# Will this change to a Trainium2 kernel pass its check?

The kernel runs 3 model parts in a row (bertl, olmo1, exaone) on the 8 cores of one Trainium2 chip. It is written with Tile and Bass and kept as a source tree under src/, which a build step joins into one file. The check builds it, runs it in the instruction-level simulator with the race detector on, and compares the outputs with a reference. The source before the change passes.

## The change

~~~diff
--- a/src/bertl/close.py
+++ b/src/bertl/close.py
@@ -1,7 +1,7 @@
 from src.bertl.config import A, B, EPS
 from src.common import rows
-from src.common.base import ALU, P
-from src.common.order import end
+from src.common.base import P
+from src.common.order import after, end
 def run(k, name, chunks):
     nc, t, g = k.nc, k.t, A if name == "A" else B
     ve, pe = k.ve[3], k.pe[3]
@@ -9,21 +9,20 @@
     z, y0, tmp = (t[f"b_{n}{name}"] for n in ("z", "y0", "st"))
     each = 8 // len(chunks)
     with k.section(f"b_close{name}") as ends:
+        rows.add_rows(k, bank, g.width, t[f"b_x1{name}"], t[f"b_bd{name}"])
         blocks = g.width // P
         for b in range(blocks):
             for r in range(8):
                 for q in range(g.parts):
                     c = q * blocks + b
                     src = t[chunks[c // each]][:].rearrange("p r (b c) -> p r b c", c=g.tok)
-                    ins = nc.tensor.matmul(bank[q * g.tok : (q + 1) * g.tok, b * P : (b + 1) * P], src[:, r, c % each, :], t["ident"][:], start=r == 0, stop=r == 7)
+                    ins = nc.tensor.matmul(bank[q * g.tok : (q + 1) * g.tok, b * P : (b + 1) * P], src[:, r, c % each, :], t["ident"][:], start=False, stop=r == 7, skip_group_check=True)
         pe.up(ins)
-        nc.vector.wait_ge(pe.sem, pe.n)
-        ve.up(nc.vector.tensor_tensor(z[:], bank[:, 0 : g.width], z[:], ALU.add))
-        nc.vector.wait_ge(ve.sem, ve.n)
-        mean, rstd = rows.stats(k, z[:], g, tmp[:], sbank, EPS)
-        rows.center(k, y0[:], z[:], mean, rstd)
-        rows.gain(k, y0[:], y0[:], t[f"b_gm{name}"][:], t[f"b_bm{name}"][:])
+        after(nc.vector, pe)
+        rowz = bank[:, 0 : g.width]
+        mean, rstd = rows.stats(k, rowz, g, tmp[:], sbank, EPS)
+        rows.apply(k, y0[:], rowz, mean, rstd, t[f"b_gm{name}"][:], t[f"b_bm{name}"][:], z[:])
         end(ends, ve, z, y0, tmp, bank, sbank, t[f"b_gm{name}"], t[f"b_bm{name}"], t["eps5"])
-        end(ends, pe, *(t[c] for c in chunks), t["ident"], t[g.mean])
+        end(ends, pe, *(t[c] for c in chunks), t["ident"], t[g.mean], t[f"b_x1{name}"], t[f"b_bd{name}"])
         end(ends, k.po[2], t["half"])
 
--- a/src/bertl/out.py
+++ b/src/bertl/out.py
@@ -1,38 +1,32 @@
 from src.bertl.config import EPS, GROUPS
 from src.common import rows
-from src.common.base import ALU
-from src.common.order import end
+from src.common.order import after, end
 BANKS = {"A": (0, 1, 2), "B": (3, 4, 5)}
 def project(k):
     nc, t, made = k.nc, k.t, k.pe[0]
     with k.section("b_project") as ends:
         for name, g in GROUPS:
+            rows.add_rows(k, k.bank[BANKS[name][0]], g.width, t[f"b_xo{name}"], t[f"b_bo{name}"])
+        for name, g in GROUPS:
             col = 0 if name == "A" else 64
             bank = k.bank[BANKS[name][0]]
             for r in range(8):
                 for q in range(g.parts):
-                    ins = nc.tensor.matmul(bank[q * g.tok : (q + 1) * g.tok, 0 : g.width], t["b_got"][:, r, col : col + g.tok], t[f"b_wo{r // 2}"][:, r % 2, q * g.width : (q + 1) * g.width], start=r == 0, stop=r == 7)
+                    ins = nc.tensor.matmul(bank[q * g.tok : (q + 1) * g.tok, 0 : g.width], t["b_got"][:, r, col : col + g.tok], t[f"b_wo{r // 2}"][:, r % 2, q * g.width : (q + 1) * g.width], start=False, stop=r == 7, skip_group_check=True)
             made.up(ins)
-            end(ends, made, bank)
-        end(ends, made, t["b_got"], *(t[f"b_wo{i}"] for i in range(4)))
+            end(ends, made, bank, t[f"b_xo{name}"], t[f"b_bo{name}"])
+        end(ends, made, t["b_got"], t["ident"], *(t[f"b_wo{i}"] for i in range(4)))
 def norm(k, name, g):
     nc, t = k.nc, k.t
     ve, pe = k.ve[3], k.pe[3]
     bank, sbank, fbank = (k.bank[i] for i in BANKS[name])
     z, x1, tmp = (t[f"b_{n}{name}"] for n in ("z", "x1", "st"))
     with k.section(f"b_norm{name}") as ends:
-        ve.up(nc.vector.tensor_tensor(z[:], t[f"b_xo{name}"][:], t[f"b_bo{name}"][:], ALU.add))
-        nc.vector.wait_ge(ve.sem, ve.n)
-        ve.up(nc.vector.tensor_tensor(z[:], bank[:, 0 : g.width], z[:], ALU.add))
-        nc.vector.wait_ge(ve.sem, ve.n)
-        mean, rstd = rows.stats(k, z[:], g, tmp[:], sbank, EPS)
-        rows.center(k, x1[:], z[:], mean, rstd)
-        rows.gain(k, x1[:], x1[:], t[f"b_ga{name}"][:], t[f"b_ba{name}"][:])
+        rowz = bank[:, 0 : g.width]
+        mean, rstd = rows.stats(k, rowz, g, tmp[:], sbank, EPS)
+        rows.apply(k, x1[:], rowz, mean, rstd, t[f"b_ga{name}"][:], t[f"b_ba{name}"][:], z[:])
         rows.flip(k, t[f"b_x1t{name}"][:], x1[:], fbank, g.width)
-        flipped = ve.n
-        ve.up(nc.vector.tensor_tensor(z[:], x1[:], t[f"b_bd{name}"][:], ALU.add))
-        end(ends, ve, t[f"b_x1t{name}"], at=flipped)
-        end(ends, ve, z, x1, tmp, bank, sbank, fbank, *(t[f"b_{n}{name}"] for n in ("xo", "bo", "ga", "ba", "bd")), t["eps5"])
+        end(ends, ve, z, x1, tmp, t[f"b_x1t{name}"], bank, sbank, fbank, t[f"b_ga{name}"], t[f"b_ba{name}"], t["eps5"])
         end(ends, pe, t["ident"], t[g.mean])
         end(ends, k.po[2], t["half"])
 
--- a/src/common/rows.py
+++ b/src/common/rows.py
@@ -1,5 +1,6 @@
 from dataclasses import dataclass
 from src.common.base import ALU
+from src.common.order import after
 @dataclass(frozen=True)
 class Group:
     tok: int
@@ -12,29 +13,31 @@
     nc, t, ve, pe, po = k.nc, k.t, k.ve[3], k.pe[3], k.po[2]
     st, mv, m, r = tmp[:, 0:6], tmp[:, 6:8], tmp[:, 8:10], tmp[:, 10:11]
     ve.up(nc.vector.bn_stats(st, z))
-    nc.vector.wait_ge(ve.sem, ve.n)
+    after(nc.vector, ve)
     ve.up(nc.vector.bn_aggr(mv, st))
-    nc.vector.wait_ge(ve.sem, ve.n)
+    after(nc.vector, ve)
     ve.up(nc.vector.scalar_tensor_tensor(mv[:, 1:2], mv[:, 0:1], mv[:, 0:1], mv[:, 1:2], ALU.mult, ALU.add))
-    nc.tensor.wait_ge(ve.sem, ve.n)
+    after(nc.tensor, ve)
     pe.up(nc.tensor.matmul(bank[:, 0:2], t[g.mean][:], mv, start=True, stop=True))
-    nc.vector.wait_ge(pe.sem, pe.n)
+    after(nc.vector, pe)
     ve.up(nc.vector.tensor_tensor(m, bank[:, 0:2], t[eps][:], ALU.add))
-    nc.vector.wait_ge(ve.sem, ve.n)
+    after(nc.vector, ve)
     ve.up(nc.vector.scalar_tensor_tensor(r, m[:, 0:1], m[:, 0:1], m[:, 1:2], ALU.mult, ALU.subtract, reverse1=True))
-    nc.gpsimd.wait_ge(ve.sem, ve.n)
+    after(nc.gpsimd, ve)
     po.up(nc.gpsimd.tensor_tensor(r, r, t["half"][:], ALU.pow))
-    nc.vector.wait_ge(po.sem, po.n)
     return m[:, 0:1], r
-def center(k, out, z, mean, rstd):
-    ve = k.ve[3]
-    ve.up(k.nc.vector.tensor_scalar(out, z, mean, rstd, ALU.subtract, ALU.mult))
-    k.nc.vector.wait_ge(ve.sem, ve.n)
-def gain(k, out, z, g, b):
-    ve = k.ve[3]
-    ve.up(k.nc.vector.tensor_tensor(out, z, g, ALU.mult))
-    k.nc.vector.wait_ge(ve.sem, ve.n)
-    ve.up(k.nc.vector.tensor_tensor(out, out, b, ALU.add))
+def apply(k, out, z, mean, rstd, gain, bias, scratch):
+    nc, ve = k.nc, k.ve[3]
+    ve.up(nc.vector.scalar_tensor_tensor(scratch, z, mean, gain, ALU.subtract, ALU.mult))
+    after(nc.vector, ve)
+    after(nc.vector, k.po[2])
+    if bias is None:
+        ve.up(nc.vector.tensor_scalar(out, scratch, rstd, None, ALU.mult))
+    else:
+        ve.up(nc.vector.scalar_tensor_tensor(out, scratch, rstd, bias, ALU.mult, ALU.add))
+def add_rows(k, bank, width, *tensors):
+    for i, x in enumerate(tensors):
+        k.nc.tensor.matmul(bank[:, 0:width], k.t["ident"][:], x[:], start=i == 0, stop=False, skip_group_check=True)
 def flip(k, out, src, bank, width):
     nc, t, ve, pe = k.nc, k.t, k.ve[3], k.pe[3]
     n = width // 128
--- a/src/olmo1/enter.py
+++ b/src/olmo1/enter.py
@@ -1,5 +1,6 @@
 from src.common import rows
-from src.common.order import end
+from src.common.base import ALU
+from src.common.order import after, end
 from src.olmo1.config import ENTRY, EPS
 def run(k):
     nc, t = k.nc, k.t
@@ -7,7 +8,8 @@
     y, n0 = t["b_y0A"], t["o_n0"]
     with k.section("o_enter") as ends:
         mean, rstd = rows.stats(k, y[:], ENTRY, t["o_st0"][:], k.bank[2], EPS)
-        rows.center(k, n0[:], y[:], mean, rstd)
+        after(nc.vector, k.po[2])
+        ve.up(nc.vector.tensor_scalar(n0[:], y[:], mean, rstd, ALU.subtract, ALU.mult))
         rows.flip(k, t["o_nt"][:], n0[:], k.bank[5], 512)
         end(ends, ve, y, n0, t["o_nt"], t["o_st0"], k.bank[2], k.bank[5], t["eps6"])
         end(ends, pe, t["ident"], t["mean2"])
--- a/src/olmo1/ffn.py
+++ b/src/olmo1/ffn.py
@@ -1,32 +1,40 @@
 from src.common.base import ACT, ALU, P
-from src.common.order import end
+from src.common.order import after, end
 def gate_up(k, name, lo, hi):
     nc, t = k.nc, k.t
-    gated, upped = k.pe[0], k.pe[1]
+    made = {"g": k.pe[0], "u": k.pe[1]}
     acted, done = k.ac[0], k.ve[0]
     hg, hid, sg = t[f"o_hg{name}"], t["o_hid"], t["o_sg"]
     with k.section(f"o_up{name}{lo}") as ends:
-        for i, j in enumerate(range(lo, hi)):
-            pair = k.bank[2 * (j % 2)], k.bank[2 * (j % 2) + 1]
-            for bank, n, count, free in ((pair[0], "g", gated, acted), (pair[1], "u", upped, done)):
-                if i >= 2:
-                    nc.tensor.wait_ge(free.sem, i - 1)
-                for kt in range(16):
-                    q, b = divmod(kt, 4)
-                    at = b * P + q * 32
-                    ins = nc.tensor.matmul(bank[:, 0:256], t[f"o_w{n}{kt // 2}"][:, kt % 2, j * P : (j + 1) * P], hg[:, :, at : at + 32], start=kt == 0, stop=kt == 15)
-                count.up(ins)
-            nc.scalar.wait_ge(gated.sem, i + 1)
-            if i >= 2:
-                nc.scalar.wait_ge(done.sem, i - 1)
-            acted.up(nc.scalar.activation(sg[:, j % 2, :], pair[0][:, 0:256], ACT.Silu))
-            nc.vector.wait_ge(upped.sem, i + 1)
-            nc.vector.wait_ge(acted.sem, i + 1)
-            done.up(nc.vector.tensor_tensor(hid[:, j, :], pair[1][:, 0:256], sg[:, j % 2, :], ALU.mult))
-        end(ends, upped, hg, *(t[f"o_w{n}{i}"] for n in "gu" for i in range(8)))
-        used = {j % 2 for j in range(lo, hi)}
-        end(ends, acted, *(k.bank[2 * u] for u in used))
-        end(ends, done, hid, sg, *(k.bank[2 * u + 1] for u in used))
+        used = set()
+        for u in range(lo, hi):
+            j, n = u // 2, "gu"[u % 2]
+            bank, free = k.bank[u % 4], (acted, done)[u % 2]
+            if u - 4 >= lo:
+                nc.tensor.wait_ge(free.sem, free.n - 1)
+            for kt in range(16):
+                q, b = divmod(kt, 4)
+                at = b * P + q * 32
+                ins = nc.tensor.matmul(bank[:, 0:256], t[f"o_w{n}{kt // 2}"][:, kt % 2, j * P : (j + 1) * P], hg[:, :, at : at + 32], start=kt == 0, stop=kt == 15)
+            made[n].up(ins)
+            used.add((n, u % 4))
+            if n == "g":
+                after(nc.scalar, made["g"])
+                if u - 3 >= lo:
+                    nc.scalar.wait_ge(done.sem, done.n - 1)
+                acted.up(nc.scalar.activation(sg[:, j % 2, :], bank[:, 0:256], ACT.Silu))
+            else:
+                after(nc.vector, made["u"])
+                if u > lo:
+                    after(nc.vector, acted)
+                done.up(nc.vector.tensor_tensor(hid[:, j, :], bank[:, 0:256], sg[:, j % 2, :], ALU.mult))
+        last = made["gu"[(hi - 1) % 2]]
+        end(ends, last, hg)
+        for n in {n for n, _ in used}:
+            end(ends, made[n], *(t[f"o_w{n}{i}"] for i in range(8)))
+            end(ends, acted if n == "g" else done, sg, *(k.bank[b] for m, b in used if m == n))
+        if done.n:
+            end(ends, done, hid)
 def down(k, name, lo, hi):
     nc, t = k.nc, k.t
     made, by_ve, by_ac = k.pe[2], k.ve[1], k.ac[1]
@@ -49,6 +57,7 @@
                 by_ac.up(nc.scalar.copy(to[:, :, c % 8, :], src))
         end(ends, made, hid, *(t[f"o_wd{j}"] for j in range(8)))
         n = min(hi - lo, 4)
-        end(ends, by_ve, out, *(k.bank[i] for i in range(1, n, 2)))
+        if n > 1:
+            end(ends, by_ve, out, *(k.bank[i] for i in range(1, n, 2)))
         end(ends, by_ac, out, *(k.bank[i] for i in range(0, n, 2)))
 
--- a/src/olmo1/out.py
+++ b/src/olmo1/out.py
@@ -1,33 +1,34 @@
 from src.common import rows
-from src.common.base import ALU
-from src.common.order import end
+from src.common.order import after, end
 from src.olmo1.config import EPS, G
 BANKS = {"A": (0, 1, 2), "B": (3, 4, 7)}
 def project(k):
     nc, t, made = k.nc, k.t, k.pe[0]
     with k.section("o_project") as ends:
+        for name in "AB":
+            rows.add_rows(k, k.bank[BANKS[name][0]], 512, t[f"o_yd{name}"])
         for name, col in (("A", 0), ("B", 32)):
             bank = k.bank[BANKS[name][0]]
             for i in range(16):
                 h, r = divmod(i, 8)
                 for q in range(4):
-                    ins = nc.tensor.matmul(bank[q * 32 : q * 32 + 32, :], t[f"o_got{h}"][:, r, col : col + 32], t[f"o_wo{2 * r + h}"][:, q * 512 : q * 512 + 512], start=i == 0, stop=i == 15)
+                    ins = nc.tensor.matmul(bank[q * 32 : q * 32 + 32, :], t[f"o_got{h}"][:, r, col : col + 32], t[f"o_wo{2 * r + h}"][:, q * 512 : q * 512 + 512], start=False, stop=i == 15, skip_group_check=True)
             made.up(ins)
-            end(ends, made, bank)
-        end(ends, made, t["o_got0"], t["o_got1"], *(t[f"o_wo{i}"] for i in range(16)))
+            end(ends, made, bank, t[f"o_yd{name}"])
+        end(ends, made, t["o_got0"], t["o_got1"], t["ident"], *(t[f"o_wo{i}"] for i in range(16)))
 def norm(k, name):
     nc, t = k.nc, k.t
-    ve, pe = k.ve[3], k.pe[3]
+    ve, pe, kept = k.ve[3], k.pe[3], k.ac[3]
     bank, sbank, fbank = (k.bank[i] for i in BANKS[name])
     x1, h2, tmp = (t[f"o_{n}{name}"] for n in ("x1", "h2", "st"))
     with k.section(f"o_norm{name}") as ends:
-        ve.up(nc.vector.tensor_tensor(x1[:], bank[:], t[f"o_yd{name}"][:], ALU.add))
-        nc.vector.wait_ge(ve.sem, ve.n)
-        mean, rstd = rows.stats(k, x1[:], G, tmp[:], sbank, EPS)
-        rows.center(k, h2[:], x1[:], mean, rstd)
-        ve.up(nc.vector.tensor_tensor(h2[:], h2[:], t["o_gm"][:], ALU.mult))
+        mean, rstd = rows.stats(k, bank[:], G, tmp[:], sbank, EPS)
+        rows.apply(k, h2[:], bank[:], mean, rstd, t["o_gm"][:], None, t["o_u"][:])
+        after(nc.scalar, ve)
+        kept.up(nc.scalar.copy(x1[:], bank[:]))
         rows.flip(k, t[f"o_ht{name}"][:], h2[:], fbank, 512)
-        end(ends, ve, x1, h2, tmp, t[f"o_ht{name}"], bank, sbank, fbank, t[f"o_yd{name}"], t["o_gm"], t["eps6"])
+        end(ends, ve, h2, tmp, t[f"o_ht{name}"], sbank, fbank, t["o_u"], t["o_gm"], t["eps6"])
+        end(ends, kept, x1, bank)
         end(ends, pe, t["ident"], t["mean4"])
         end(ends, k.po[2], t["half"])
 
--- a/src/olmo1/plan.py
+++ b/src/olmo1/plan.py
@@ -22,6 +22,7 @@
     rows += [(f"o_wu{i}", (67 + 4 * i) * KB, (P, 2, 1024), BF, "o_qkv", "o_upB") for i in range(8)]
     rows += [(f"o_wd{j}", (99 + 4 * j) * KB, (P, 2048), BF, "o_ffnA", "o_downB") for j in range(8)]
     rows += [("o_gm", 175 * KB, (P, 512), BF, "o_attend", "o_out"), ("o_hid", 131 * KB, (P, 8, 256), BF, "o_ffnA", "o_downB")]
+    rows += [("o_u", 195 * KB, (P, 512), F32, "o_out", "o_out")]
     rows += [("o_sg", 163 * KB, (P, 2, 256), BF, "o_ffnA", "o_upB")]
     for i, n in enumerate("AB"):
         rows += [
--- a/src/schedule.py
+++ b/src/schedule.py
@@ -28,8 +28,8 @@
     b_loads.second(k)
     o_loads.projections(k)
     b_flip.run(k)
+    b_attend.run(k)
     o_tables.run(k)
-    b_attend.run(k)
     with meeting(k, [t["b_got"]]) as m:
         scatter(m, 0, t["b_got"][:], t["b_mix"][:])
     o_fold.run(k, "q")
@@ -80,7 +80,7 @@
     o_loads.down(k, gate=k.pe[0])
     e_loads.attention(k)
     e_loads.past(k, "v")
-    o_ffn.gate_up(k, "A", 0, 8)
+    o_ffn.gate_up(k, "A", 0, 16)
     for n, g in GROUPS:
         store_y0(k, g, 256 if n == "A" else 0, t[f"b_y0{n}"], y0[n])
     with meeting(k, [t["o_yg0"], t["o_yg1"]]) as m:
@@ -107,51 +107,51 @@
 def group_b(k):
     t = k.t
     e_loads.small(k)
-    o_ffn.gate_up(k, "B", 0, 1)
+    o_ffn.gate_up(k, "B", 0, 2)
     o_close.run(k, "A")
     with meeting(k, [t["e_xg"]], "e") as m:
         e_qkv.enter(k)
         gather(m, 0, t["e_xg"][:], t["e_xs"][:])
-    o_ffn.gate_up(k, "B", 1, 3)
+    o_ffn.gate_up(k, "B", 2, 5)
     e_qkv.run(k)
-    o_ffn.gate_up(k, "B", 3, 4)
+    o_ffn.gate_up(k, "B", 5, 8)
     e_attend.turn(k)
-    o_ffn.gate_up(k, "B", 4, 5)
+    o_ffn.gate_up(k, "B", 8, 9)
     e_attend.scores(k)
     e_loads.tiles(k, "e_wg", "exaone_w_gate")
-    o_ffn.gate_up(k, "B", 5, 6)
+    o_ffn.gate_up(k, "B", 9, 12)
     e_attend.flip(k)
-    o_ffn.gate_up(k, "B", 6, 7)
     e_attend.mix(k)
     e_loads.tiles(k, "e_wu", "exaone_w_up")
-    o_ffn.gate_up(k, "B", 7, 8)
-    e_loads.tiles(k, "e_wd", "exaone_w_down")
+    o_ffn.gate_up(k, "B", 12, 13)
     with meeting(k, [t["e_parts0"]], "e") as m:
         e_out.partial(k, "a", "e_wo", 2, "e_mT")
         gather(m, 0, t["e_parts0"][:], t["e_part"][:])
+    o_ffn.gate_up(k, "B", 13, 16)
+    send_rows(k, "A")
+    e_loads.tiles(k, "e_wd", "exaone_w_down")
+    store_rows(k, "A")
+    e_out.total(k, "a", "e_parts0")
+    o_ffn.down(k, "B", 0, 2)
+    e_out.add_norm(k, "a", 16)
     with meeting(k, [t["o_yg0"]]) as m:
-        o_ffn.down(k, "B", 0, 4)
-        o_ffn.down(k, "B", 4, 8)
+        o_ffn.down(k, "B", 2, 6)
+        e_ffn.run(k)
+        o_ffn.down(k, "B", 6, 8)
         scatter(m, 0, t["o_yg0"][:], t["o_yp0"][:])
-    e_out.total(k, "a", "e_parts0")
-    o_ffn.down(k, "B", 8, 10)
-    e_out.add_norm(k, "a", 16)
-    o_ffn.down(k, "B", 10, 12)
-    e_ffn.run(k)
-    o_ffn.down(k, "B", 12, 14)
     with meeting(k, [t["e_parts1"]], "e") as m:
         e_out.partial(k, "m", "e_wd", 4, "e_hid")
         gather(m, 0, t["e_parts1"][:], t["e_part"][:])
     with meeting(k, [t["o_yg1"]]) as m:
+        o_ffn.down(k, "B", 8, 13)
+        e_out.total(k, "m", "e_parts1")
+        o_ffn.down(k, "B", 13, 14)
+        e_out.add_norm(k, "m", 32)
         o_ffn.down(k, "B", 14, 16)
         scatter(m, 0, t["o_yg1"][:], t["o_yp1"][:])
-    send_rows(k, "A")
-    e_out.total(k, "m", "e_parts1")
-    e_out.add_norm(k, "m", 32)
+    e_close.run(k)
+    k.stores.put(k.outs[2][:, :], t["e_row"][:].rearrange("i h p c -> i (h p c)"))
     o_close.run(k, "B")
     send_rows(k, "B")
-    e_close.run(k)
-    store_rows(k, "A")
-    k.stores.put(k.outs[2][:, :], t["e_row"][:].rearrange("i h p c -> i (h p c)"))
     store_rows(k, "B")
 
~~~

## Review

The diff adds a scratch tile o_u at 195 KB in src/olmo1/plan.py, live only over o_out, and 512 float32 values per partition there. Which other tiles does this plan place near that address, and over which periods do they live?

~~~text
$ cat -n src/olmo1/plan.py | sed -n '1,60p'
1	from src.common.arena import KB
2	from src.common.base import BF, F32, P
3	def wo_life(i):
4	    return "b_qkv" if i < 3 else "b_out" if i < 12 else "b_up"
5	def table():
6	    rows = [(f"o_raw{n}", at * KB, (P, 16, 256), BF, "start", "b_up") for n, at in zip("qkv", (19, 27, 85))]
7	    rows += [("o_wf", 163 * KB, (P, 8, 768), BF, "b_out", "o_qkv"), ("o_fold", 175 * KB, (P, 4, 256), F32, "b_out", "b_up")]
8	    rows += [(f"o_cs{i}", (179 + i) * KB, (P, 4, P), BF, "start", "b_flip") for i in range(2)]
9	    rows += [("vecs", 181 * KB, (48, P), BF, "start", "b_flip"), ("cols", 205 * KB + 512, (P, 48), F32, "b_flip", "end")]
10	    rows += [("o_cst", 193 * KB, (P, 2, 512), BF, "b_flip", "o_qkv")]
11	    rows += [("o_n0", 96 * KB, (P, 512), BF, "b_close", "o_enter"), ("o_nt", 97 * KB, (P, 512), BF, "b_close", "o_enter")]
12	    rows += [("o_ng", 175 * KB, (P, 8, 512), BF, "o_enter", "o_qkv")]
13	    rows += [("o_rope", 183 * KB, (P, 4, 512), BF, "o_qkv", "o_qkv")]
14	    rows += [(f"o_{n}{h}", (187 + 2 * h + i) * KB, (P, 512), BF, "o_qkv", "o_attend") for h in range(2) for i, n in enumerate("qk")]
15	    rows += [("o_v", 191 * KB, (P, 4, 256), BF, "o_qkv", "o_attend")]
16	    rows += [("o_p", 183 * KB, (P, 4, 512), BF, "o_attend", "o_attend"), ("o_pT", 195 * KB, (P, 3, 512), BF, "o_attend", "o_attend")]
17	    rows += [(f"o_mix{h}", (198 + h) * KB, (P, 8, 64), BF, "o_attend", "o_out") for h in range(2)]
18	    rows += [(f"o_got{h}", (200 + h) * KB, (P, 8, 64), BF, "o_attend", "o_out") for h in range(2)]
19	    rows += [("o_sm", 205 * KB + 704, (P, 4, 4), F32, "o_attend", "o_attend"), ("o_st0", 205 * KB + 768, (P, 12), F32, "b_close", "o_enter")]
20	    rows += [(f"o_wo{i}", (99 + 4 * i) * KB, (P, 2048), BF, wo_life(i), "o_out") for i in range(16)]
21	    rows += [(f"o_wg{i}", (35 + 4 * i) * KB, (P, 2, 1024), BF, "b_close", "o_upB") for i in range(8)]
22	    rows += [(f"o_wu{i}", (67 + 4 * i) * KB, (P, 2, 1024), BF, "o_qkv", "o_upB") for i in range(8)]
23	    rows += [(f"o_wd{j}", (99 + 4 * j) * KB, (P, 2048), BF, "o_ffnA", "o_downB") for j in range(8)]
24	    rows += [("o_gm", 175 * KB, (P, 512), BF, "o_attend", "o_out"), ("o_hid", 131 * KB, (P, 8, 256), BF, "o_ffnA", "o_downB")]
25	    rows += [("o_sg", 163 * KB, (P, 2, 256), BF, "o_ffnA", "o_upB")]
26	    for i, n in enumerate("AB"):
27	        rows += [
28	            (f"o_yd{n}", (202 + i) * KB, (P, 512), BF, "o_enter", "o_out"),
29	            (f"o_x1{n}", (167 + 2 * i) * KB, (P, 512), F32, "o_out", "o_close" + n),
30	            (f"o_h2{n}", (171 + i) * KB, (P, 512), BF, "o_out", "o_out"),
31	            (f"o_ht{n}", (173 + i) * KB, (P, 512), BF, "o_out", "o_ffnA"),
32	            (f"o_hg{n}", (176 + 8 * i) * KB, (P, 8, 512), BF, "o_out", "o_ffnA" if n == "A" else "o_upB"),
33	            (f"o_st{n}", 205 * KB + 832 + 64 * i, (P, 12), F32, "o_out", "o_out"),
34	            (f"o_all{n}", (51 + 8 * i) * KB, (P, 8, 512), BF, "e_out", "end"),
35	            (f"o_y1{n}", (164 + i) * KB, (P, 512), BF, "o_close" + n, "end"),
36	        ]
37	    for i in range(2):
38	        rows += [(f"o_yp{i}", (135 + 4 * i) * KB, (P, 8, 256), BF, "o_ffnA", "o_closeB"), (f"o_yg{i}", (143 + 4 * i) * KB, (P, 8, 256), BF, "o_ffnA", "o_closeB")]
39	    return rows
~~~

In the Olmo table o_u covers 195 to 197 KB; o_pT starts there but lives in o_attend. The o_all tiles start in e_out at 51 KB, over o_wg4 onward, which live to o_upB. The diff moves gate_up and sends in src/schedule.py: where do the period names and steps stand there?

~~~text
$ cat -n src/schedule.py | sed -n '1,80p'
1	from src.bertl import attend as b_attend, close as b_close, ffn as b_ffn, flip as b_flip, loads as b_loads, out as b_out
2	from src.bertl import plan as b_plan
3	from src.bertl.config import GROUPS
4	from src.common import consts
5	from src.common.base import BF
6	from src.common.exchange import gather, meeting, scatter
7	from src.common.first import Stores, to_first
8	from src.exaone import attend as e_attend, close as e_close, ffn as e_ffn, keys as e_keys, loads as e_loads, out as e_out
9	from src.exaone import plan as e_plan, qkv as e_qkv
10	from src.olmo1 import attend as o_attend, close as o_close, enter as o_enter, ffn as o_ffn, fold as o_fold, loads as o_loads, out as o_out
11	from src.olmo1 import plan as o_plan, qkv as o_qkv, tables as o_tables
12	LIFE = ["start", "b_flip", "b_qkv", "b_attend", "b_out", "b_up", "b_down", "b_close", "o_enter", "e_keys", "o_qkv", "o_attend", "o_out"]
13	LIFE += ["o_ffnA", "o_closeA", "e_qkv", "e_attend", "e_flip", "e_mix", "o_upB", "e_out", "e_norm", "e_ffn", "o_downB", "o_closeB", "e_close", "end"]
14	def place(k, arena):
15	    for table in (consts.table("start", "end"), b_plan.table(), o_plan.table(), e_plan.table()):
16	        arena.place(table, LIFE)
17	def run(k):
18	    k.stores = Stores(k)
19	    bertl(k)
20	    olmo1(k)
21	    group_b(k)
22	def bertl(k):
23	    t = k.t
24	    b_loads.first(k)
25	    consts.make(k.nc, t)
26	    b_loads.vectors(k)
27	    o_loads.first(k)
28	    b_loads.second(k)
29	    o_loads.projections(k)
30	    b_flip.run(k)
31	    o_tables.run(k)
32	    b_attend.run(k)
33	    with meeting(k, [t["b_got"]]) as m:
34	        scatter(m, 0, t["b_got"][:], t["b_mix"][:])
35	    o_fold.run(k, "q")
36	    b_out.project(k)
37	    with meeting(k, [t["b_xgA"], t["b_xgB"]]) as m:
38	        for i, (n, g) in enumerate(GROUPS):
39	            b_out.norm(k, n, g)
40	            gather(m, i, t[f"b_xg{n}"][:], t[f"b_x1t{n}"][:])
41	    o_fold.run(k, "k")
42	    o_fold.run(k, "v")
43	    o_loads.output(k, 0, 8, gate=k.pe[0])
44	    e_loads.past(k, "k")
45	    b_ffn.up(k, "A")
46	    with meeting(k, [t[f"b_yg{i}"] for i in range(3)]) as m:
47	        for i in range(2):
48	            b_ffn.down(k, "A", 4 * i, 4 * i + 4, t[f"b_yp{i}"])
49	            scatter(m, i, t[f"b_yg{i}"][:], t[f"b_yp{i}"][:])
50	        b_ffn.up(k, "B")
51	        b_ffn.down(k, "B", 0, 8, t["b_yp2"])
52	        scatter(m, 2, t["b_yg2"][:], t["b_yp2"][:])
53	    o_loads.hidden(k, "g", gate=k.pe[3])
54	    b_close.run(k, "A", ["b_yg0", "b_yg1"])
55	    with meeting(k, [t["o_ng"]]) as m:
56	        o_enter.run(k)
57	        gather(m, 0, t["o_ng"][:], t["o_nt"][:])
58	    b_close.run(k, "B", ["b_yg2"])
59	    o_enter.residual(k)
60	    e_keys.run(k)
61	def olmo1(k):
62	    t = k.t
63	    o_loads.output(k, 8, 16, gate=k.pe[0])
64	    o_loads.hidden(k, "u")
65	    o_qkv.run(k)
66	    y0 = {n: k.nc.dram_tensor(f"y0{n}", [8, 128, g.width], BF) for n, g in GROUPS}
67	    with meeting(k, list(y0.values()), "first0") as m:
68	        for i, n in enumerate("AB"):
69	            to_first(k, m, i, y0[n][:, :, :], lambda r: [(y0[n][r, :, :], t[f"b_y0{n}"][:])])
70	    o_loads.gain(k)
71	    o_attend.run(k)
72	    with meeting(k, [t["o_got0"], t["o_got1"]]) as m:
73	        for h in range(2):
74	            scatter(m, h, t[f"o_got{h}"][:], t[f"o_mix{h}"][:])
75	    o_out.project(k)
76	    with meeting(k, [t["o_hgA"], t["o_hgB"]]) as m:
77	        for i, n in enumerate("AB"):
78	            o_out.norm(k, n)
79	            gather(m, i, t[f"o_hg{n}"][:], t[f"o_ht{n}"][:])
80	    o_loads.down(k, gate=k.pe[0])
~~~

The preceding look at src/olmo1/plan.py gave the periods as names, not their order. The diff also reorders the second half of src/schedule.py. Which steps follow group A, and which tiles do the store and send helpers touch?

~~~text
$ cat -n src/schedule.py | sed -n '80,158p'
80	    o_loads.down(k, gate=k.pe[0])
81	    e_loads.attention(k)
82	    e_loads.past(k, "v")
83	    o_ffn.gate_up(k, "A", 0, 8)
84	    for n, g in GROUPS:
85	        store_y0(k, g, 256 if n == "A" else 0, t[f"b_y0{n}"], y0[n])
86	    with meeting(k, [t["o_yg0"], t["o_yg1"]]) as m:
87	        for c in range(2):
88	            o_ffn.down(k, "A", 8 * c, 8 * c + 8)
89	            scatter(m, c, t[f"o_yg{c}"][:], t[f"o_yp{c}"][:])
90	def store_y0(k, g, at, own, others):
91	    for q in range(g.parts):
92	        part, col = slice(q * g.tok, (q + 1) * g.tok), slice(q * g.width, (q + 1) * g.width)
93	        k.stores.put(k.outs[0][at : at + g.tok, col], own[part, :])
94	        rest = k.outs[0][at + g.tok : at + 8 * g.tok, col].rearrange("(r i) c -> r i c", i=g.tok)
95	        k.stores.put(rest, others[1:8, part, :])
96	def send_rows(k, n):
97	    t = k.t
98	    with meeting(k, [t[f"o_all{n}"]], "first" + n) as m:
99	        to_first(k, m, 0, t[f"o_all{n}"][:], lambda r: [(t[f"o_all{n}"][:, r, :], t[f"o_y1{n}"][:])])
100	def store_rows(k, n):
101	    t = k.t
102	    for q in range(4):
103	        part = slice(32 * q, 32 * q + 32)
104	        dst = k.outs[1][:, q * 512 : q * 512 + 512].rearrange("(r n i) c -> n i r c", n=2, i=32)["AB".index(n)]
105	        k.stores.put(dst[:, 0, :], t[f"o_y1{n}"][part, :])
106	        k.stores.put(dst[:, 1:8, :], t[f"o_all{n}"][part, 1:8, :])
107	def group_b(k):
108	    t = k.t
109	    e_loads.small(k)
110	    o_ffn.gate_up(k, "B", 0, 1)
111	    o_close.run(k, "A")
112	    with meeting(k, [t["e_xg"]], "e") as m:
113	        e_qkv.enter(k)
114	        gather(m, 0, t["e_xg"][:], t["e_xs"][:])
115	    o_ffn.gate_up(k, "B", 1, 3)
116	    e_qkv.run(k)
117	    o_ffn.gate_up(k, "B", 3, 4)
118	    e_attend.turn(k)
119	    o_ffn.gate_up(k, "B", 4, 5)
120	    e_attend.scores(k)
121	    e_loads.tiles(k, "e_wg", "exaone_w_gate")
122	    o_ffn.gate_up(k, "B", 5, 6)
123	    e_attend.flip(k)
124	    o_ffn.gate_up(k, "B", 6, 7)
125	    e_attend.mix(k)
126	    e_loads.tiles(k, "e_wu", "exaone_w_up")
127	    o_ffn.gate_up(k, "B", 7, 8)
128	    e_loads.tiles(k, "e_wd", "exaone_w_down")
129	    with meeting(k, [t["e_parts0"]], "e") as m:
130	        e_out.partial(k, "a", "e_wo", 2, "e_mT")
131	        gather(m, 0, t["e_parts0"][:], t["e_part"][:])
132	    with meeting(k, [t["o_yg0"]]) as m:
133	        o_ffn.down(k, "B", 0, 4)
134	        o_ffn.down(k, "B", 4, 8)
135	        scatter(m, 0, t["o_yg0"][:], t["o_yp0"][:])
136	    e_out.total(k, "a", "e_parts0")
137	    o_ffn.down(k, "B", 8, 10)
138	    e_out.add_norm(k, "a", 16)
139	    o_ffn.down(k, "B", 10, 12)
140	    e_ffn.run(k)
141	    o_ffn.down(k, "B", 12, 14)
142	    with meeting(k, [t["e_parts1"]], "e") as m:
143	        e_out.partial(k, "m", "e_wd", 4, "e_hid")
144	        gather(m, 0, t["e_parts1"][:], t["e_part"][:])
145	    with meeting(k, [t["o_yg1"]]) as m:
146	        o_ffn.down(k, "B", 14, 16)
147	        scatter(m, 0, t["o_yg1"][:], t["o_yp1"][:])
148	    send_rows(k, "A")
149	    e_out.total(k, "m", "e_parts1")
150	    e_out.add_norm(k, "m", 32)
151	    o_close.run(k, "B")
152	    send_rows(k, "B")
153	    e_close.run(k)
154	    store_rows(k, "A")
155	    k.stores.put(k.outs[2][:, :], t["e_row"][:].rearrange("i h p c -> i (h p c)"))
156	    store_rows(k, "B")
~~~

The period list is printed, with o_out before o_ffnA and e_out after o_upB; the arena maps names to it. The diff calls after and end from src/common/order.py and k.section with new names. Where are after, end, section and the semaphore count defined, and who else names semaphores there?

~~~text
$ grep -rnE 'def |class |clear|free_tile|add_dep|Semaphore|alloc' src/common
src/common/first.py:4:def to_first(k, cc, i, recv, sends):
src/common/first.py:16:class Stores:
src/common/first.py:17:    def __init__(self, k):
src/common/first.py:19:    def put(self, out, src):
src/common/arena.py:4:class Arena:
src/common/arena.py:5:    def __init__(self, k, stack):
src/common/arena.py:9:        k.bank = [nc.alloc_psum_tensor(f"bank{i}", [P, 512], F32) for i in range(8)]
src/common/arena.py:10:    def place(self, table, life):
src/common/arena.py:18:            self.k.t[name] = self.k.nc.alloc_sbuf_tensor_at(name, list(shape), dtype, offset=self.base + at)
src/common/arena.py:19:def _product(shape):
src/common/stream.py:2:class Stream:
src/common/stream.py:3:    def __init__(self, k):
src/common/stream.py:5:        self.sems = [k.tc.alloc_semaphore(f"load{i}") for i in range(RING)]
src/common/stream.py:6:    def feed(self, name, loads, queue=None, gate=None):
src/common/stream.py:20:def spread(dst, vec, g):
src/common/order.py:2:class Count:
src/common/order.py:3:    def __init__(self, tc, name):
src/common/order.py:4:        self.sem, self.n, self.past = tc.alloc_semaphore(name), 0, 0
src/common/order.py:5:    def up(self, ins, by=1):
src/common/order.py:9:class Kit:
src/common/order.py:10:    def __init__(self, tc, ins, outs):
src/common/order.py:17:    def section(self, name):
src/common/order.py:28:def end(ends, count, *tensors, at=None):
src/common/order.py:30:def after(engine, count):
src/common/rows.py:4:class Group:
src/common/rows.py:9:    def mean(self):
src/common/rows.py:11:def stats(k, z, g, tmp, bank, eps):
src/common/rows.py:29:def center(k, out, z, mean, rstd):
src/common/rows.py:33:def gain(k, out, z, g, b):
src/common/rows.py:38:def flip(k, out, src, bank, width):
src/common/consts.py:15:def table(first, last):
src/common/consts.py:17:def make(nc, t):
src/common/consts.py:18:    def fill(name, value):
src/common/consts.py:20:    def bands(name, steps, value):
src/common/consts.py:23:    def keep(name, pattern, op, value, base=0, mult=1):
src/common/exchange.py:4:def meeting(k, recvs, stream=None):
src/common/exchange.py:7:def scatter(cc, i, recv, send):
src/common/exchange.py:10:def gather(cc, i, recv, send):
src/common/exchange.py:13:def gather_dram(cc, i, recv, send):
~~~

The grep pointed to src/common/order.py lines 2 to 30 for Count, section, end and after. Is the end mark what orders one section after another, is a count reset at a section's end, and what does after wait for?

~~~text
$ cat -n src/common/order.py | sed -n '1,45p'
1	from contextlib import contextmanager
2	class Count:
3	    def __init__(self, tc, name):
4	        self.sem, self.n, self.past = tc.alloc_semaphore(name), 0, 0
5	    def up(self, ins, by=1):
6	        ins.then_inc(self.sem, by)
7	        self.n += by
8	        return self.n
9	class Kit:
10	    def __init__(self, tc, ins, outs):
11	        self.tc, self.nc, self.ins, self.outs = tc, tc.nc, ins, outs
12	        for name, n in (("pe", 4), ("ac", 4), ("ve", 5), ("po", 3)):
13	            setattr(self, name, [Count(tc, f"{name}{i}") for i in range(n)])
14	        self.counts = [*self.pe, *self.ac, *self.ve, *self.po]
15	        self.t = {}
16	    @contextmanager
17	    def section(self, name):
18	        for c in self.counts:
19	            c.past, c.n = c.past + c.n, 0
20	        ends, done = [], {}
21	        with self.tc.tile_critical(name=name, done=done):
22	            yield ends
23	            for c in self.counts:
24	                if c.n:
25	                    done[c.sem, c.n] = []
26	            for c, n, tensors in ends:
27	                done.setdefault((c.sem, n), []).extend(x[:] for x in tensors)
28	def end(ends, count, *tensors, at=None):
29	    ends.append((count, count.n if at is None else at, tensors))
30	def after(engine, count):
31	    engine.wait_ge(count.sem, count.n)
~~~

The grep of src/common named stats, center, gain and flip in src/common/rows.py; the change rewrites stats, replaces center and gain, and leaves flip as it is. Which waits did they carry, and what does flip wait for before it reads its source, given that apply ends without a wait?

~~~text
$ cat -n src/common/rows.py | sed -n '1,60p'
1	from dataclasses import dataclass
2	from src.common.base import ALU
3	@dataclass(frozen=True)
4	class Group:
5	    tok: int
6	    parts: int
7	    width: int
8	    @property
9	    def mean(self):
10	        return f"mean{self.parts}"
11	def stats(k, z, g, tmp, bank, eps):
12	    nc, t, ve, pe, po = k.nc, k.t, k.ve[3], k.pe[3], k.po[2]
13	    st, mv, m, r = tmp[:, 0:6], tmp[:, 6:8], tmp[:, 8:10], tmp[:, 10:11]
14	    ve.up(nc.vector.bn_stats(st, z))
15	    nc.vector.wait_ge(ve.sem, ve.n)
16	    ve.up(nc.vector.bn_aggr(mv, st))
17	    nc.vector.wait_ge(ve.sem, ve.n)
18	    ve.up(nc.vector.scalar_tensor_tensor(mv[:, 1:2], mv[:, 0:1], mv[:, 0:1], mv[:, 1:2], ALU.mult, ALU.add))
19	    nc.tensor.wait_ge(ve.sem, ve.n)
20	    pe.up(nc.tensor.matmul(bank[:, 0:2], t[g.mean][:], mv, start=True, stop=True))
21	    nc.vector.wait_ge(pe.sem, pe.n)
22	    ve.up(nc.vector.tensor_tensor(m, bank[:, 0:2], t[eps][:], ALU.add))
23	    nc.vector.wait_ge(ve.sem, ve.n)
24	    ve.up(nc.vector.scalar_tensor_tensor(r, m[:, 0:1], m[:, 0:1], m[:, 1:2], ALU.mult, ALU.subtract, reverse1=True))
25	    nc.gpsimd.wait_ge(ve.sem, ve.n)
26	    po.up(nc.gpsimd.tensor_tensor(r, r, t["half"][:], ALU.pow))
27	    nc.vector.wait_ge(po.sem, po.n)
28	    return m[:, 0:1], r
29	def center(k, out, z, mean, rstd):
30	    ve = k.ve[3]
31	    ve.up(k.nc.vector.tensor_scalar(out, z, mean, rstd, ALU.subtract, ALU.mult))
32	    k.nc.vector.wait_ge(ve.sem, ve.n)
33	def gain(k, out, z, g, b):
34	    ve = k.ve[3]
35	    ve.up(k.nc.vector.tensor_tensor(out, z, g, ALU.mult))
36	    k.nc.vector.wait_ge(ve.sem, ve.n)
37	    ve.up(k.nc.vector.tensor_tensor(out, out, b, ALU.add))
38	def flip(k, out, src, bank, width):
39	    nc, t, ve, pe = k.nc, k.t, k.ve[3], k.pe[3]
40	    n = width // 128
41	    to = bank[:].bitcast(src.dtype)
42	    nc.tensor.wait_ge(ve.sem, ve.n)
43	    for b in range(n):
44	        ins = nc.tensor.transpose(to[:, b * 128 : b * 128 + 128], src[:, b * 128 : b * 128 + 128], t["ident"][:])
45	    pe.up(ins)
46	    nc.vector.wait_ge(pe.sem, pe.n)
47	    ve.up(nc.vector.tensor_copy(out, to[:, 0 : n * 128]))
~~~

A section hands every tensor in ends to a count, and apply, like gain, ends without a wait; where flip follows, it waits for ve.n. The diff now reads b_x1 and b_bd in close and runs b_attend before o_tables, whose o_cs and vecs end in b_flip. What does BERT-L's plan place there, and until when do b_x1, b_bd and b_z live?

~~~text
$ cat -n src/bertl/plan.py | sed -n '1,60p'
1	from src.bertl.config import GROUPS, ROWS
2	from src.common.arena import KB
3	from src.common.base import BF, F32, P
4	def table():
5	    rows = [(f"b_x{i}", (99 + 2 * i) * KB, (P, 1024), BF, "start", "b_flip") for i in range(6)]
6	    rows += [(f"b_xt{b}", (111 + 6 * b) * KB, (P, 8, 384), BF, "b_flip", "b_attend") for b in range(2)]
7	    rows += [(f"b_w{n}", (123 + 2 * i) * KB, (P, 8, P), BF, "start", "b_attend") for i, n in enumerate("qkv")]
8	    for b in range(2):
9	        rows += [(f"b_{n}t{b}", 129 * KB + 768 * (2 * i + b), (P, 384), BF, "b_qkv", "b_attend") for i, n in enumerate("qk")]
10	        rows += [(f"b_v{b}", 132 * KB + 768 * b, (P, 3, P), BF, "b_qkv", "b_attend")]
11	        rows += [(f"b_pT{b}", 136 * KB + 512 + 4608 * b, (P, 2, 3, 384), BF, "b_attend", "b_attend")]
12	    rows += [("b_p", 133 * KB + 512, (P, 4, 384), BF, "b_attend", "b_attend"), ("b_sm", 145 * KB + 512, (P, 4, 4), F32, "b_attend", "b_attend")]
13	    rows += [(f"b_wo{i}", (147 + 4 * i) * KB, (P, 2, 1024), BF, "start", "b_out") for i in range(4)]
14	    for i, (n, _) in enumerate(ROWS):
15	        rows += [(f"b_{n}A", (183 + i) * KB, (P, 512), BF, "start", "b_close"), (f"b_{n}B", 189 * KB + 512 * i, (P, 256), BF, "start", "b_close")]
16	    rows += [(f"b_b{n}", 192 * KB + 32 * i, (P, 4 if n == "up" else 1), F32, "start", "b_down") for i, n in enumerate(("q", "k", "up"))]
17	    rows += [("b_bv", 192 * KB + 256, (P, P), BF, "start", "b_attend")]
18	    rows += [("b_mix", 199 * KB + 512, (P, 8, 96), BF, "b_attend", "b_out"), ("b_got", 201 * KB, (P, 8, 96), BF, "b_attend", "b_out")]
19	    rows += [("b_wup", 35 * KB, (P, 8, 512), BF, "start", "b_down"), ("b_wdn", 43 * KB, (P, 4, 1024), BF, "start", "b_down")]
20	    for n, g in GROUPS:
21	        a = n == "A"
22	        size = g.width * 2
23	        rows += [
24	            (f"b_z{n}", (195 if a else 197) * KB, (P, g.width), F32, "b_out", "b_close"),
25	            (f"b_xo{n}", (198 if a else 199) * KB, (P, g.width), BF, "start", "b_out"),
26	            (f"b_xg{n}", (51 if a else 59) * KB, (P, 8, g.width), BF, "b_out", "b_down"),
27	            (f"b_hid{n}", (63 if a else 67) * KB, (P, 4, 8 * g.tok), BF, "b_up", "b_down"),
28	            (f"b_x1{n}", 93 * KB + (0 if a else 1024), (P, g.width), BF, "b_out", "b_close"),
29	            (f"b_x1t{n}", 94 * KB + (512 if a else 1536), (P, g.width), BF, "b_out", "b_up"),
30	            (f"b_st{n}", 98 * KB + (0 if a else 64), (P, 12), F32, "b_out", "b_close"),
31	            (f"b_y0{n}", 204 * KB + (0 if a else 1024), (P, g.width), BF, "b_close", "o_out"),
32	        ]
33	    rows += [(f"b_yp{i}", (69 + 4 * i) * KB, (P, 8, 256), BF, "b_down", "b_close") for i in range(3)]
34	    rows += [(f"b_yg{i}", (81 + 4 * i) * KB, (P, 8, 256), BF, "b_down", "b_close") for i in range(3)]
35	    return rows
~~~

BERT-L's plan keeps b_x1, b_z and the ROWS tiles to b_close, b_xo to b_out, and no b_attend row lies on 179 to 182 KB, where o_cs and vecs lie. The second half moves EXAONE loads, sends and down against each other. Which addresses and periods has that plan?

~~~text
$ grep -rnE . src/exaone/plan.py
1:from src.common.arena import KB
2:from src.common.base import BF, F32, P
3:def table():
4:    rows = [(f"e_kp{i}", (19 + 4 * i) * KB, (P, 4, 8, 64), BF, "b_down", "e_keys") for i in range(4)]
5:    rows += [(f"e_kT{i}", (3 + 4 * i) * KB, (P, 4, 512), BF, "e_keys", "e_attend") for i in range(4)]
6:    rows += [(f"e_vp{i}", (19 + 4 * i) * KB, (P, 4, 8, 64), BF, "o_qkv", "e_mix") for i in range(4)]
7:    rows += [("e_w", 151 * KB, (P, 16, 384), BF, "o_ffnA", "e_qkv"), ("e_wo", 192 * KB, (P, 2, 2048), BF, "o_ffnA", "e_out")]
8:    rows += [("e_wg", 3 * KB, (P, 16, 512), BF, "e_flip", "e_ffn"), ("e_wu", 19 * KB, (P, 16, 512), BF, "o_upB", "e_ffn")]
9:    rows += [("e_wd", 35 * KB, (P, 4, 2048), BF, "e_out", "e_close"), ("e_row", 67 * KB, (16, 2, P, 8), BF, "e_close", "e_close")]
10:    rows += [("e_xs", 166 * KB, (P, 256), BF, "o_closeA", "e_qkv"), ("e_xg", 176 * KB, (P, 8, 256), BF, "o_closeA", "e_qkv")]
11:    rows += [("e_gqk", 171 * KB, (16, 5, 64), BF, "o_closeA", "e_qkv"), ("e_cs", 171 * KB + 640, (16, 2, 32), BF, "o_closeA", "e_qkv")]
12:    rows += [("e_q", 180 * KB, (16, 5, 64), F32, "e_qkv", "e_qkv"), ("e_sq", 181 * KB + 256, (16, 5, 64), F32, "e_qkv", "e_qkv")]
13:    rows += [("e_qd", 182 * KB + 512, (16, 5, 2, 64), BF, "e_qkv", "e_attend"), ("e_rs", 166 * KB + 512, (16, 8), F32, "e_qkv", "e_qkv")]
14:    rows += [("e_vn", 166 * KB + 544, (16, 64), BF, "e_qkv", "e_mix"), ("e_qT", 205 * KB, (P, 5, 16), BF, "e_attend", "e_attend")]
15:    rows += [("e_qb", 200 * KB, (P, 16, 16, 4), BF, "e_attend", "e_attend"), ("e_p", 202 * KB, (64, 2, 4, P), BF, "e_attend", "e_flip")]
16:    rows += [("e_pT", 204 * KB, (P, 8, 64), BF, "e_flip", "e_mix"), ("e_sm", 166 * KB + 672, (64, 8), F32, "e_attend", "e_attend")]
17:    rows += [("e_pnm", 166 * KB + 704, (64, 16), BF, "e_attend", "e_flip"), ("e_pn", 166 * KB + 736, (16, 64), BF, "e_flip", "e_mix")]
18:    rows += [("e_mT", 166 * KB + 864, (P, 2, 16), BF, "e_mix", "e_out")]
19:    rows += [("e_x1", 172 * KB, (P, 256), F32, "e_qkv", "e_close"), ("e_x1h", 173 * KB, (P, 256), BF, "e_norm", "e_close")]
20:    rows += [("e_part", 173 * KB + 512, (P, 256), BF, "e_out", "e_close"), ("e_sq2", 174 * KB, (P, 256), F32, "e_out", "e_close")]
21:    rows += [("e_t", 175 * KB, (P, 256), F32, "e_out", "e_close"), ("e_ss", 205 * KB + 160, (P, 2, 16), F32, "e_out", "e_close")]
22:    rows += [("e_parts0", 176 * KB, (P, 8, 256), BF, "e_out", "e_norm"), ("e_parts1", 180 * KB, (P, 8, 256), BF, "e_ffn", "e_close")]
23:    rows += [("e_sg", 171 * KB + 768, (P, 4, 16), BF, "e_ffn", "e_ffn"), ("e_hid", 171 * KB + 896, (P, 4, 16), BF, "e_ffn", "e_ffn")]
24:    return rows
~~~

The plan shows addresses and periods; the moves also change which meeting, load queue or gate stands ahead. How do meeting, scatter, gather, to_first, Stores and the gated feed wait, and does a gate read a count that the new order changes?

~~~text
$ grep -rnE 'gate|wait|queue|yield|tile_|stream|cc\.|done|dma_start|offset|past|life|raise|assert|put|with |for ' src/common
src/common/first.py:5:    for arm in k.tc.SwitchCoreId([mybir.EngineType.Pool], n=128):
src/common/first.py:9:            for dst, src in sends(rank):
src/common/first.py:10:                cc.remote_dma(dst, src, remote_sem=cc.sems[i], pid=peer.peer_pid, routing_id=peer.peer_routing_id, dma_engine_mask=peer.peer_dma_mask)
src/common/first.py:12:            cc.wait_entry_barrier(synchronizes=[])
src/common/first.py:13:            masks = [get_cc_xor_peer_info(arm.logical ^ r, r).peer_dma_mask for r in range(1, CORES)]
src/common/first.py:14:            total = sum(mask.bit_count() * len(sends(r + 1)) for r, mask in enumerate(masks))
src/common/first.py:15:            cc.wait_inc(cc.sems[i], total, acquire=[recv])
src/common/first.py:19:    def put(self, out, src):
src/common/first.py:20:        self.k.nc.sync.dma_start(out=out, in_=src, cond=self.pid == 0)
src/common/arena.py:9:        k.bank = [nc.alloc_psum_tensor(f"bank{i}", [P, 512], F32) for i in range(8)]
src/common/arena.py:10:    def place(self, table, life):
src/common/arena.py:11:        for name, at, shape, dtype, first, last in table:
src/common/arena.py:13:            a, b = life.index(first), life.index(last)
src/common/arena.py:14:            assert at % 32 == 0 and at + size <= SIZE and a <= b, name
src/common/arena.py:15:            for other, lo, hi, c, d in self.placed:
src/common/arena.py:16:                assert at >= hi or at + size <= lo or a > d or b < c, f"{name} meets {other}"
src/common/arena.py:18:            self.k.t[name] = self.k.nc.alloc_sbuf_tensor_at(name, list(shape), dtype, offset=self.base + at)
src/common/arena.py:21:    for s in shape:
src/common/stream.py:5:        self.sems = [k.tc.alloc_semaphore(f"load{i}") for i in range(RING)]
src/common/stream.py:6:    def feed(self, name, loads, queue=None, gate=None):
src/common/stream.py:8:        queue = queue or nc.sync
src/common/stream.py:9:        for i in range(0, len(loads), RING):
src/common/stream.py:10:            done = {}
src/common/stream.py:11:            with self.k.tc.tile_critical(name=f"{name}{i}", done=done):
src/common/stream.py:12:                if gate and not i:
src/common/stream.py:13:                    queue.wait_ge(gate.sem, gate.past + gate.n + 1)
src/common/stream.py:14:                for tensor, parts in loads[i : i + RING]:
src/common/stream.py:17:                    for dst, src in parts:
src/common/stream.py:18:                        queue.dma_start(out=dst, in_=src).then_inc(sem, 16)
src/common/stream.py:19:                    done[sem, 16 * len(parts)] = [tensor[:]]
src/common/stream.py:21:    return [(dst[q * g.tok : (q + 1) * g.tok, :], vec[q * g.width : (q + 1) * g.width].partition_broadcast(g.tok)) for q in range(g.parts)]
src/common/order.py:4:        self.sem, self.n, self.past = tc.alloc_semaphore(name), 0, 0
src/common/order.py:12:        for name, n in (("pe", 4), ("ac", 4), ("ve", 5), ("po", 3)):
src/common/order.py:13:            setattr(self, name, [Count(tc, f"{name}{i}") for i in range(n)])
src/common/order.py:18:        for c in self.counts:
src/common/order.py:19:            c.past, c.n = c.past + c.n, 0
src/common/order.py:20:        ends, done = [], {}
src/common/order.py:21:        with self.tc.tile_critical(name=name, done=done):
src/common/order.py:22:            yield ends
src/common/order.py:23:            for c in self.counts:
(69 lines in all)
~~~

The Olmo and EXAONE rows and the arena assert (src/common/arena.py 16) leave o_all, e_wd and e_parts0 off live gate_up tiles; the feed gate waits past + n + 1 (stream.py 13). Meeting lines were cut off. The diff cuts down into unequal ranges such as 13 to 14: how does its body pick banks, output and waits?

~~~text
$ cat -n src/olmo1/ffn.py | sed -n '28,56p'
28	        end(ends, acted, *(k.bank[2 * u] for u in used))
29	        end(ends, done, hid, sg, *(k.bank[2 * u + 1] for u in used))
30	def down(k, name, lo, hi):
31	    nc, t = k.nc, k.t
32	    made, by_ve, by_ac = k.pe[2], k.ve[1], k.ac[1]
33	    hid, out = t["o_hid"], t[f"o_yp{lo // 8}"]
34	    to = out[:].rearrange("p s (b c) -> p s b c", c=32)
35	    with k.section(f"o_down{name}{lo}") as ends:
36	        for i, c in enumerate(range(lo, hi)):
37	            bank = k.bank[i % 4]
38	            if i >= 4:
39	                nc.tensor.wait_ge(*((by_ve if i % 2 else by_ac).sem, (i - 4) // 2 + 1))
40	            for j in range(8):
41	                ins = nc.tensor.matmul(bank[:, 0:256], t[f"o_wd{j}"][:, c * P : (c + 1) * P], hid[:, j, :], start=j == 0, stop=j == 7)
42	            made.up(ins)
43	            src = bank[:, 0:256].rearrange("p (s c) -> p s c", s=8)
44	            if i % 2:
45	                nc.vector.wait_ge(made.sem, i + 1)
46	                by_ve.up(nc.vector.tensor_copy(to[:, :, c % 8, :], src))
47	            else:
48	                nc.scalar.wait_ge(made.sem, i + 1)
49	                by_ac.up(nc.scalar.copy(to[:, :, c % 8, :], src))
50	        end(ends, made, hid, *(t[f"o_wd{j}"] for j in range(8)))
51	        n = min(hi - lo, 4)
52	        end(ends, by_ve, out, *(k.bank[i] for i in range(1, n, 2)))
53	        end(ends, by_ac, out, *(k.bank[i] for i in range(0, n, 2)))
~~~

The diff drops center and gain from src/common/rows.py, and takes the po wait out of stats; it also runs b_attend before o_tables, which may fill cols. Who else calls these, who reads cols, vecs and o_cs, and how does meeting open?

~~~text
$ grep -rnE 'rows\.(stats|center|gain|flip|apply)|"cols"|"vecs"|o_cst|"o_cs|def meeting|with k\.tc|collective|yield|b_bd|b_xo|"o_yd|o_yd\{|"ident"|gate_up\(|ffn\.down' src
src/olmo1/tables.py:6:    cst = t["o_cst"]
src/olmo1/tables.py:11:                ins = nc.tensor.transpose(bank[:, (4 * i + b) * P : (4 * i + b + 1) * P], t[f"o_cs{i}"][:, b, :], t["ident"][:])
src/olmo1/tables.py:13:        pe.up(nc.tensor.transpose(other[:, 0:48], t["vecs"][:], t["ident"][0:48, 0:48]))
src/olmo1/tables.py:19:        ve.up(nc.vector.tensor_copy(t["cols"][:], other[:, 0:48]))
src/olmo1/tables.py:20:        end(ends, pe, t["o_cs0"], t["o_cs1"], t["vecs"], t["ident"])
src/olmo1/tables.py:21:        end(ends, ve, cst, t["cols"], k.bank[6], k.bank[7])
src/olmo1/close.py:12:                    ins = nc.tensor.matmul(bank[q * 32 : q * 32 + 32, b * P : (b + 1) * P], src[:, r, (4 * q + b) % 8, :], t["ident"][:], start=r == 0, stop=r == 7)
src/olmo1/close.py:16:        end(ends, pe, t["o_yg0"], t["o_yg1"], t["ident"])
src/olmo1/plan.py:8:    rows += [(f"o_cs{i}", (179 + i) * KB, (P, 4, P), BF, "start", "b_flip") for i in range(2)]
src/olmo1/plan.py:9:    rows += [("vecs", 181 * KB, (48, P), BF, "start", "b_flip"), ("cols", 205 * KB + 512, (P, 48), F32, "b_flip", "end")]
src/olmo1/plan.py:10:    rows += [("o_cst", 193 * KB, (P, 2, 512), BF, "b_flip", "o_qkv")]
src/olmo1/plan.py:28:            (f"o_yd{n}", (202 + i) * KB, (P, 512), BF, "o_enter", "o_out"),
src/olmo1/fold.py:12:            half.up(nc.scalar.activation(tmp, raw[:, u, :], ACT.Copy, scale=t["cols"][:, u : u + 1]))
src/olmo1/fold.py:14:            whole.up(nc.vector.scalar_tensor_tensor(t["o_wf"][:, u, col : col + 256], raw[:, 8 + u, :], t["cols"][:, 8 + u : 9 + u], tmp, ALU.mult, ALU.add))
src/olmo1/fold.py:15:        end(ends, whole, raw, t["o_wf"], t["o_fold"], t["cols"])
src/olmo1/enter.py:9:        mean, rstd = rows.stats(k, y[:], ENTRY, t["o_st0"][:], k.bank[2], EPS)
src/olmo1/enter.py:10:        rows.center(k, n0[:], y[:], mean, rstd)
src/olmo1/enter.py:11:        rows.flip(k, t["o_nt"][:], n0[:], k.bank[5], 512)
src/olmo1/enter.py:13:        end(ends, pe, t["ident"], t["mean2"])
src/olmo1/enter.py:22:                moved.up(nc.gpsimd.tensor_copy(t[f"o_yd{n}"][32 * q : 32 * q + 32, :], t["b_y0A"][src : src + 32, :]))
src/olmo1/enter.py:23:        end(ends, moved, t["o_ydA"], t["o_ydB"], t["b_y0A"])
src/olmo1/ffn.py:3:def gate_up(k, name, lo, hi):
src/olmo1/loads.py:8:        k.stream.feed("o_cs", [(t[f"o_cs{i}"], [(t[f"o_cs{i}"][:, :, h * 64 : h * 64 + 64], src) for h in range(2)])])
src/olmo1/loads.py:9:    vecs = [(t["vecs"][16 * i : 16 * i + 16, :], I[n][:].rearrange("(k p) -> k p", p=P)) for i, n in enumerate(("olmo1_g_a", "exaone_g_a2", "exaone_g_m2"))]
src/olmo1/loads.py:10:    k.stream.feed("vecs", [(t["vecs"], vecs)])
src/olmo1/attend.py:23:            scored.up(nc.tensor.matmul(bank[:, i * P : m], t["ident"][:], t["causal"][:], start=False, stop=True))
src/olmo1/attend.py:30:                ins = nc.tensor.transpose(bank[:, j * P : (j + 1) * P], p[:, u % 4, j * P : (j + 1) * P], t["ident"][:])
src/olmo1/attend.py:93:        end(ends, mixed, *(t[f"o_{n}{h}"] for n in "qk" for h in range(2)), t["o_v"], p, pT, t["ident"], t["causal"])
src/olmo1/qkv.py:10:    ng, wf, cst = t["o_ng"], t["o_wf"], t["o_cst"]
src/olmo1/out.py:24:        ve.up(nc.vector.tensor_tensor(x1[:], bank[:], t[f"o_yd{name}"][:], ALU.add))
src/olmo1/out.py:26:        mean, rstd = rows.stats(k, x1[:], G, tmp[:], sbank, EPS)
src/olmo1/out.py:27:        rows.center(k, h2[:], x1[:], mean, rstd)
src/olmo1/out.py:29:        rows.flip(k, t[f"o_ht{name}"][:], h2[:], fbank, 512)
src/olmo1/out.py:30:        end(ends, ve, x1, h2, tmp, t[f"o_ht{name}"], bank, sbank, fbank, t[f"o_yd{name}"], t["o_gm"], t["eps6"])
src/olmo1/out.py:31:        end(ends, pe, t["ident"], t["mean4"])
src/bertl/flip.py:5:        ins = k.nc.tensor.transpose(bank[:, kt * P : (kt + 1) * P], k.t[f"b_x{i}"][:, kt::8], k.t["ident"][:])
src/bertl/flip.py:23:            end(ends, flipped, t[f"b_x{i}"], t["ident"])
src/bertl/close.py:18:                    ins = nc.tensor.matmul(bank[q * g.tok : (q + 1) * g.tok, b * P : (b + 1) * P], src[:, r, c % each, :], t["ident"][:], start=r == 0, stop=r == 7)
src/bertl/close.py:23:        mean, rstd = rows.stats(k, z[:], g, tmp[:], sbank, EPS)
src/bertl/close.py:24:        rows.center(k, y0[:], z[:], mean, rstd)
(93 lines in all)
~~~

In down, range 13 to 14 runs one column on bank 0, skips by_ve, and lo // 8 picks the right output for each new cut; cols is filled in tables.py 19 and read in fold.py 12 and 14, on the lines shown. The grep did not show how meeting opens: what does it wait for, now that total, e_ffn and add_norm run inside?

~~~text
$ cat -n src/common/exchange.py | sed -n '1,20p'
1	from contextlib import contextmanager
2	from src.common.base import GROUP
3	@contextmanager
4	def meeting(k, recvs, stream=None):
5	    with k.tc.collective(replica_groups=GROUP, shared_outs=[r[:] for r in recvs], sems=len(recvs), stream=stream) as cc:
6	        yield cc
7	def scatter(cc, i, recv, send):
8	    n = cc.remote_dma_broadcast_einops(recv, send, remote_sem=cc.sems[i], rearrange="R p S f -> S p R f")
9	    cc.wait_inc(cc.sems[i], n, acquire=[recv])
10	def gather(cc, i, recv, send):
11	    n = cc.remote_dma_broadcast_einops(recv, send, remote_sem=cc.sems[i], repeat="R p f -> S p R f")
12	    cc.wait_inc(cc.sems[i], n, acquire=[recv])
13	def gather_dram(cc, i, recv, send):
14	    n = cc.remote_dma_broadcast_einops(recv, send, remote_sem=cc.sems[i], repeat="R p f -> S R p f")
15	    cc.wait_inc(cc.sems[i], n, acquire=[recv])
~~~

exchange.py 4-15 shows that meeting opens one collective over its receive tiles and that wait_inc acquires the receive tile; the entry wait inside the library was not read. Bytes, ends and counts are followed on printed lines. Does the check on the changed kernel agree that none of the hazards fires?

## Verdict

1. The change accumulates residual and bias in PSUM, normalises from the bank, counts gate_up in half columns, and moves steps. 2. Bytes: o_u is 195 to 197 KB in o_out. b_zA ends in b_close, o_pT in o_attend, e_wo starts in o_ffnA, and o_mix0 starts at 198 KB. b_x1 and the ROWS tiles live to b_close. arena.py 16 refuses tiles that overlap in both bytes and periods. 3. Lost wait: stats no longer waits for po, but apply and o_enter do before they use rstd. The first operation of apply reads mean, two values away from r (rows.py 13). The scalar copy of the bank waits for apply and ends the bank. flip waits for ve.n (rows.py 42). 4. Counts: at unit u the bank's previous reader is u - 4, which is value free.n - 1; the reader of sg is u - 3, which is done.n - 1. Each is exact when lo is odd as well. Across sections sg ends on the counts used. The gate (stream.py 13) still meets the first pe[0] increment of gate_up A. 5. down: lo // 8 suits each new range, and range 13 to 14 skips by_ve. 6. Order: o_all (51 to 67 KB) and e_wd (35 to 51 KB) are filled after gate_up 13 to 16; e_parts0 (176 to 180 KB) misses o_hgB. cols is read in fold.py, after o_tables. 7. Open: the collective's entry wait in the new order, and acceptance of mixed-region accumulation. Both are likely sound, so passes weighs most.

Forecast: passes.

## The check

~~~text
tile_stack_bertl_olmo1_exaone.py: 38 modules, 1486 lines
Relative error of output 0 in the simulator: 3.488e-03
Relative error of output 1 in the simulator: 6.119e-03
Relative error of output 2 in the simulator: 9.056e-03
1 passed
~~~

## What the pass rests on

The kernel passed, with relative errors between 3.488e-03 and 9.056e-03. stats no longer ends with the vector engine's wait for po[2], and apply waits only before its second operation. Is that one wait what orders the gpsimd power before the vector read of rstd?

In apply, the wait of the vector engine on po[2] guards r, the eleventh value of tmp. The gpsimd power in stats rewrites r in place, and the second vector operation of apply reads it as rstd. The wait on ve[3] just before covers vector work alone, so it does not order the power. Without the po[2] wait that read has no order against the gpsimd write, and the race detector should report it, likely first in b_normA.

~~~diff
--- a/src/common/rows.py
+++ b/src/common/rows.py
@@ -30,7 +30,6 @@
     nc, ve = k.nc, k.ve[3]
     ve.up(nc.vector.scalar_tensor_tensor(scratch, z, mean, gain, ALU.subtract, ALU.mult))
     after(nc.vector, ve)
-    after(nc.vector, k.po[2])
     if bias is None:
         ve.up(nc.vector.tensor_scalar(out, scratch, rstd, None, ALU.mult))
     else:
~~~

Likely a data race: RaceCondition between the gpsimd power that writes r and the vector scalar_tensor_tensor in apply that reads it, on tile b_stA, in src/common/rows.py.

~~~text
tile_stack_bertl_olmo1_exaone.py: 38 modules, 1485 lines
E   concourse.bass_interp.WorkerRaceCondition: Worker process crashed during simulation: 1 (exit code 1), 2 (exit code 1), 3 (exit code 1), 4 (exit code 1), 5 (exit code 1), 6 (exit code 1), 7 (exit code 1), 8 (exit code 1)
E   Worker 1 raised bass_rust.RaceCondition: Single-core race (core 0)
E   READ(timed_kernel/b_stA_156) without proper synchronization with prior op WRITE(timed_kernel/b_stA_156) which is Pool instruction #77, but this READ is only synchronized with Pool instructions through #38.
E   Prior Instruction I-1031 :  PL TensorTensor wait:S[ve3]>=11 out=[dt.float32@timed_kernel/b_stA_156_set+10:[[12, 128], [1, 1]]] in=[dt.float32@timed_kernel/b_stA_156_set+10:[[12, 128], [1, 1]], dt.float32@timed_kernel/half_102_set:[[1, 128], [1, 1]]] op=AluOpType.pow  update:S[po2]++1 layer=timed_kernel
E   Current Instruction I-1034 : DVE TensorScalarPtr wait:S[DMASW0_88]>=48 out=[dt.bfloat16@timed_kernel/b_x1A_154_set:[[512, 128], [1, 512]]] in=[dt.float32@timed_kernel/b_zA_150_set:[[512, 128], [1, 512]], dt.float32@timed_kernel/b_stA_156_set+10:[[12, 128], [1, 1]], dt.bfloat16@timed_kernel/b_baA_134_set:[[512, 128], [1, 512]]] op0=AluOpType.mult reverse0=False op1=AluOpType.add reverse1=False apply_transpose=False is_tensor_scalar_addr=False is_scalar_tensor_tensor=True is_tensor_tensor_scan=False negate_second_output=False  update:S[ve3]++1 layer=timed_kernel
E   Prior WRITE AP: PhysicalAccessPattern(ap=[[12, 128], [1, 1]], offset=10, dtype=dt.float32, dynamic_ap_info=None, memref='timed_kernel/b_stA_156', memsetref='timed_kernel/b_stA_156_set', shape_register=None, bass_ap=None)
E   Current READ AP: PhysicalAccessPattern(ap=[[12, 128], [1, 1]], offset=10, dtype=dt.float32, dynamic_ap_info=None, memref='timed_kernel/b_stA_156', memsetref='timed_kernel/b_stA_156_set', shape_register=None, bass_ap=None)
E   Shadow view of prior WRITE:558
E   Shadow view of current READ:558
E   Prior Instruction Traceback:
E     File "test_sim_stack_bertl_olmo1_exaone.py", line 1161, in test_tile_stack_bertl_olmo1_exaone
E       _rtest()
E     File "test_sim_stack_bertl_olmo1_exaone.py", line 867, in test_tile_stack_bertl_olmo1_exaone
E       _ret = tile_stack_bertl_olmo1_exaone_kernel(tc, ins, outs)
E     File "src/main.py:22, in tile_stack_bertl_olmo1_exaone_kernel
E       schedule__run(k)
E     File "src/schedule.py:19, in schedule__run
E       schedule__bertl(k)
E     File "src/schedule.py:39, in schedule__bertl
E       bertl_out__norm(k, n, g)
E     File "src/bertl/out.py:26, in bertl_out__norm
E       mean, rstd = common_rows__stats(k, rowz, g, tmp[:], sbank, bertl_config__EPS)
E     File "src/common/rows.py:27, in common_rows__stats
E       po.up(nc.gpsimd.tensor_tensor(r, r, t["half"][:], common_base__ALU.pow))
E   Current Instruction Traceback:
E     File "test_sim_stack_bertl_olmo1_exaone.py", line 1161, in test_tile_stack_bertl_olmo1_exaone
E       _rtest()
E     File "test_sim_stack_bertl_olmo1_exaone.py", line 867, in test_tile_stack_bertl_olmo1_exaone
E       _ret = tile_stack_bertl_olmo1_exaone_kernel(tc, ins, outs)
E     File "src/main.py:22, in tile_stack_bertl_olmo1_exaone_kernel
E       schedule__run(k)
E     File "src/schedule.py:19, in schedule__run
E       schedule__bertl(k)
E     File "src/schedule.py:39, in schedule__bertl
E       bertl_out__norm(k, n, g)
E     File "src/bertl/out.py:27, in bertl_out__norm
E       common_rows__apply(k, x1[:], rowz, mean, rstd, t[f"b_ga{name}"][:], t[f"b_ba{name}"][:], z[:])
E     File "src/common/rows.py:36, in common_rows__apply
E       ve.up(nc.vector.scalar_tensor_tensor(out, scratch, rstd, bias, common_base__ALU.mult, common_base__ALU.add))
E   caused by RuntimeError: in instruction I-1034: OpDebugInfo(OpDebugInfoData { op_name: None, tensorizer_id: None, filename: Some("tile_stack_bertl_olmo1_exaone.py"), lineno: Some(128), bass_funcname: Some("common_rows__apply"), kernel_name: Some("test_tile_stack_bertl_olmo1_exaone:timed_kernel"), 
E   (The other workers' errors are in this exception's `raised`, and on stderr.)
1 failed
~~~

## Why

In src/common/rows.py the gpsimd power in stats rewrites r, which apply reads as rstd. The change moves the vector wait on po[2] from stats into apply, after the first operation, which reads mean and not r; src/olmo1/enter.py gets its own wait. With the wait in apply removed, the run failed with RaceCondition on b_stA in b_normA: the read by apply's second operation was not ordered after the power, although the wait on ve[3] stayed. That run isolates this wait alone; the gate_up counts, the PSUM accumulation, the placement of o_u and the reordered steps were not isolated. In these runs, rstd held where a vector wait on po[2] stood between the power and its first vector reader, and raced in b_normA where it was missing.

Read before the verdict: src/olmo1/plan.py:1-60, src/schedule.py:1-80, src/schedule.py:80-158, src/common/order.py:1-45, src/common/rows.py:1-60, src/bertl/plan.py:1-60, src/olmo1/ffn.py:28-56, src/common/exchange.py:1-20.
